# Will this change to a Trainium2 kernel pass its check?

The kernel runs 3 model parts in a row (t5enc, olmod, granited) on the 8 cores of one Trainium2 chip. It is written with Tile and Bass and kept as a source tree under src/, which a build step joins into one file. The check builds it, runs it in the instruction-level simulator with the race detector on, and compares the outputs with a reference. The source before the change passes.

## The change

~~~diff
--- a/src/olmod/plan.py
+++ b/src/olmod/plan.py
@@ -1,4 +1,4 @@
-from src.common.arena import Ring
+from src.common.arena import Ring, Zone
 from src.common.base import BF16, F32, KIB, N_CORES, bytes_of
 from src.common.exchange import Block
 from src.common.memory import ALIGN
@@ -26,6 +26,7 @@
     L.kt_new, L.r_qk = e("kt_new", [NG, GP, SG]), e("r_qk", [2, B], F32)
     L.v_new = spare("v_new", [NG, HD])
     masks(L, a.zone("h", 512))
+    softmax(L, Zone(a, ring[0], ring[2]))
     late_tiles(L, a.zone("f"))
     L.tp, L.ps = a.banks("olmod transposes"), a.banks("olmod")
 def early_rows(L, z):
@@ -52,13 +53,14 @@
     L.perm_f, L.perm = z("perm_f", [NR, NT, GP], F32), z("perm", [NR, NT, GP])
     L.cols = z("cols", [6], F32)
     L.eps = z("eps", [1], F32)
+def softmax(L, z):
+    L.mx, L.shift, L.sums = z("mx", [5], F32), z("shift", [1], F32), z("sums", [5], F32)
+    L.e, L.et = z("e", [NJ1 * 128]), z("et", [NJ1, PAIRS])
+    L.den, L.rden = z("den", [1], F32), z("rden", [PAIRS], F32)
 def late_tiles(L, z):
     sent = lambda name, width, dtype: aligned(L, z, name, [B, width], dtype)
     L.a_mine, L.b_mine = sent("a_mine", NL, BF16), sent("b_mine", ROW, F32)
     L.z_mine, L.d_mine = sent("z_mine", D, BF16), sent("d_mine", ROW, F32)
-    L.mx, L.shift, L.sums = z("mx", [5], F32), z("shift", [1], F32), z("sums", [5], F32)
-    L.e, L.et = z("e", [NJ1 * 128]), z("et", [NJ1, PAIRS])
-    L.den, L.rden = z("den", [1], F32), z("rden", [PAIRS], F32)
     L.mixt = z("mixt", [HL, B])
     L.mt_all, L.x1t = z("mt_all", [DC, B]), z("x1t", [DC, B])
     L.gains = z("gains", [2, NL], parts=B)
--- a/src/olmod/qkv.py
+++ b/src/olmod/qkv.py
@@ -8,7 +8,8 @@
 def transpose_x(L):
     ps = L.tp.tile([128, 1024], BF16, "tp")
     bank = blocks(ps, DC, B), ps[:, : DC * B]
-    transposed(L.nc, L.xt[:].rearrange("p c b -> p (c b)"), every(L.xn, DC), L.const.ident[:B, :B], bank)
+    out = L.xt[:].rearrange("p c b -> p (c b)")
+    transposed(L.nc, out, every(L.xn, DC), L.const.ident[:B, :B], bank, 1)
 def weight(L, n):
     return L.wqkv[n][:].rearrange("p (c n) -> p c n", c=DC)
 def project_qk(L):
--- a/src/schedule.py
+++ b/src/schedule.py
@@ -20,7 +20,7 @@
 """
 FEED_FORWARD = """
     F01 X2 F02 F03 X3 O4 O5 X4 F04 X5 olmod.allocate olmod.load_qkv G1 olmod.rows G2
-    olmod.load_keys:2 D0 G3 olmod.load_keys:4 D1 I0 olmod.x W0 G4 olmod.load_keys:5 olmod.turn_x
+    olmod.load_keys:2 D0 G3 olmod.load_keys:4 D1 I0 olmod.x W0 olmod.turn_x G4 olmod.load_keys:5
     I1 W1 olmod.queries G5 olmod.squares olmod.load_keys:7 olmod.load_values:9 olmod.masks
     olmod.tables olmod.rotation D2 D3 olmod.rotate D4 olmod.new_values D5 olmod.no_keys
     olmod.place_values olmod.load_keys:12 W2 W3 olmod.load_values:12 W4 W5 olmod.load_output
--- a/src/t5enc/plan.py
+++ b/src/t5enc/plan.py
@@ -49,6 +49,7 @@
     L.ssx, L.rstd, L.split = z("ssx", [NT], F32), z("rstd", [NT], F32), z("split", [2 * NT])
     L.nmax = z("nmax", [2 * 2 * NT], F32)
     L.rinv = z("rinv", [NT, HEADS], F32)
+    z.next = z.hi - 32
     L.mhalf = z("mhalf", [1], F32)
 def feed_forward(L, z, sums):
     L.outp = [z(f"outp{n}", [2, DC]) for n in range(2)]
~~~

## Review

The diff moves seven softmax tiles of olmod into a Zone over ring[0] to ring[2], moves olmod.turn_x earlier, passes an extra argument 1 to transposed, and pins mhalf at the end of a t5enc zone. What does the allocation in src/olmod/plan.py look like around these tiles?

~~~text
$ cat -n src/olmod/plan.py | sed -n '1,80p'
1	from src.common.arena import Ring
2	from src.common.base import BF16, F32, KIB, N_CORES, bytes_of
3	from src.common.exchange import Block
4	from src.common.memory import ALIGN
5	from src.olmod.config import (
6	    B, D, DC, FH, FL, GP, HC, HD, HL, NG, NJ, NJ1, NL, NR, NT, PAIRS, SG,
7	)
8	from src.olmod.rows import ROW
9	W = 8 * KIB
10	GROUP = 4 * KIB
11	KT = NJ * 128 * 2
12	def allocate(L):
13	    a = L.arena
14	    L.v_dram = L.nc.dram_tensor("v_new_rows", [B, NL], BF16)
15	    first, b, c, d, e = (a.zone(z) for z in "abcde")
16	    L.at_w = first.slots(W, 3)
17	    early_rows(L, first)
18	    keys, tail = b.slots(GROUP, 6), c.slots(GROUP, 5)
19	    assert c.next == d.next, "zone d follows c"
20	    L.at_keys = [*keys, d.take(GROUP), *tail]
21	    L.at_values = [*d.slots(GROUP, 9), *e.slots(GROUP, 3)]
22	    L.at_gate_up = [*keys[::2], *L.at_w[1:], tail[0], tail[2], tail[4]]
23	    landings(L, e)
24	    ring, spare = e.slots(KT, 4), a.zone("g")
25	    L.kt_ring = Ring(a.tile, [*ring, *spare.slots(KT, 2)])
26	    L.kt_new, L.r_qk = e("kt_new", [NG, GP, SG]), e("r_qk", [2, B], F32)
27	    L.v_new = spare("v_new", [NG, HD])
28	    masks(L, a.zone("h", 512))
29	    late_tiles(L, a.zone("f"))
30	    L.tp, L.ps = a.banks("olmod transposes"), a.banks("olmod")
31	def early_rows(L, z):
32	    L.xn = z("xn", [D], parts=B)
33	    L.row_b, L.row_g = z("row_b", [6, 128], parts=1), z("row_g", [2, NL], parts=1)
34	    L.rot = z("rot", [128], F32)
35	    L.xt = z("xt", [DC, B])
36	    L.sq = z("sq", [2 * HL, B])
37	    L.ss_mine = z("ss_mine", [2 * B], F32, parts=1)
38	    L.at_vn, L.at_qt = z.next, z.next + 2 * NL
39	    L.qkg, L.qk_rot = z("qkg", [2 * HL, B], F32), z("qk_rot", [2 * HL, B], F32)
40	def aligned(L, z, name, shape, dtype):
41	    return L.arena.tile(name, shape, dtype, z.take(-(-bytes_of(shape[1:], dtype) // ALIGN) * ALIGN))
42	def landings(L, z):
43	    tile = lambda name, width, dtype: aligned(L, z, name, [B, N_CORES, width], dtype)
44	    L.a_all, L.b_all = tile("a_all", NL, BF16), tile("b_all", ROW, F32)
45	    L.z_all, L.d_all = tile("z_all", NL, BF16), tile("d_all", ROW, F32)
46	    every = (L.a_all, L.b_all, L.z_all, L.d_all)
47	    L.block = Block([t[:] for t in every], len(every))
48	def masks(L, z):
49	    L.mask_a = z("mask_a", [NT, GP])
50	    L.qm = z("qm", [NR, NT, 32])
51	    L.mask_b = z("mask_b", [5, GP, SG])
52	    L.perm_f, L.perm = z("perm_f", [NR, NT, GP], F32), z("perm", [NR, NT, GP])
53	    L.cols = z("cols", [6], F32)
54	    L.eps = z("eps", [1], F32)
55	def late_tiles(L, z):
56	    sent = lambda name, width, dtype: aligned(L, z, name, [B, width], dtype)
57	    L.a_mine, L.b_mine = sent("a_mine", NL, BF16), sent("b_mine", ROW, F32)
58	    L.z_mine, L.d_mine = sent("z_mine", D, BF16), sent("d_mine", ROW, F32)
59	    L.mx, L.shift, L.sums = z("mx", [5], F32), z("shift", [1], F32), z("sums", [5], F32)
60	    L.e, L.et = z("e", [NJ1 * 128]), z("et", [NJ1, PAIRS])
61	    L.den, L.rden = z("den", [1], F32), z("rden", [PAIRS], F32)
62	    L.mixt = z("mixt", [HL, B])
63	    L.mt_all, L.x1t = z("mt_all", [DC, B]), z("x1t", [DC, B])
64	    L.gains = z("gains", [2, NL], parts=B)
65	    L.ss_a, L.r_a, L.diag = z("ss_a", [1], F32, B), z("r_a", [1], F32, B), z("diag", [B], parts=B)
66	    L.junk = [z(f"junk{n}", [128], parts=B) for n in range(2)]
67	    L.hid = [z(f"hid{k}", [HC], parts=B) for k in range(2)]
68	    L.hidt = [z(f"hidt{k}", [FH, B]) for k in range(2)]
69	    L.ss_m = z("ss_m", [1], F32, B)
70	def results(L):
71	    tile, at = L.arena.tile, L.at_values
72	    L.x1n = tile("x1n", [B, N_CORES, NL], F32, at[9])
73	    L.res = tile("res", [B, D], BF16, at[11])
74	    L.sg = tile("sg", [B, 2, FL // 2], F32, at[8])
~~~

The softmax tiles stood in zone f after d_mine; the change puts them over kt_ring slots 0 and 1, up to ring[2], so the ring's reuse decides whether they collide with keys. How do Zone, Ring and arena.tile place tiles that share bytes?

~~~text
$ cat -n src/common/arena.py | sed -n '1,80p'
1	from concourse import bass
2	from src.common.base import BF16, F32, P, bytes_of
3	from src.common.memory import ALIGN, BANK, BANKS, ZONES
4	class Arena:
5	    def __init__(self, sbuf, psum):
6	        self.sbuf, self.psum = sbuf, psum
7	        self.zones, at = {}, 0
8	        for name, size in ZONES:
9	            assert size % ALIGN == 0 or name == ZONES[-1][0], name
10	            self.zones[name] = (at, at + size)
11	            at += size
12	    def tile(self, name, shape, dtype, at):
13	        align = None if at % ALIGN else ALIGN
14	        return self.sbuf.tile(shape, dtype, name=name, offset=at, align_bytes=align)
15	    def zone(self, name, skip=0):
16	        lo, hi = self.zones[name]
17	        return Zone(self, lo + skip, hi)
18	    def bank(self, name, shape, dtype, n):
19	        return self.psum.tile(shape, dtype, name=name, offset=BANK * n)
20	    def banks(self, stage):
21	        return Ring(self.bank, BANKS[stage])
22	    def fixed(self, stage, columns=BANK // 4):
23	        return [self.bank(f"bank{n}", [P, columns], F32, n) for n in BANKS[stage]]
24	class Zone:
25	    def __init__(self, arena, lo, hi):
26	        self.arena, self.next, self.hi = arena, lo, hi
27	    def take(self, size):
28	        at = self.next
29	        self.next += -(-size // 32) * 32
30	        assert self.next <= self.hi, f"{self.next - self.hi} bytes too many"
31	        return at
32	    def __call__(self, name, shape, dtype=BF16, parts=P):
33	        return self.arena.tile(name, [parts, *shape], dtype, self.take(bytes_of(shape, dtype)))
34	    def slots(self, size, n):
35	        return [self.take(size) for _ in range(n)]
36	    def ring(self, shape, dtype=BF16, n=2):
37	        return Ring(self.arena.tile, self.slots(bytes_of(shape, dtype), n))
38	class Ring:
39	    def __init__(self, make, places):
40	        self.make, self.places, self.turn = make, list(places), 0
41	    def tile(self, shape, dtype, name):
42	        place = self.places[self.turn % len(self.places)]
43	        self.turn += 1
44	        return self.make(name, shape, dtype, place)
45	    def bank(self, name="bank"):
46	        return self.tile([P, BANK // 4], F32, name)
47	def cut(tile, offset, shape, dtype=BF16):
48	    flat = tile[:, offset // 2 : (offset + bytes_of(shape, dtype)) // 2]
49	    if dtype != BF16:
50	        flat = flat.bitcast(dtype)
51	    names = "abcd"[: len(shape)]
52	    if len(shape) == 1:
53	        return flat
54	    return flat.rearrange(f"p ({' '.join(names)}) -> p {' '.join(names)}", **dict(zip(names[1:], shape[1:])))
55	def backwards(ap):
56	    *outer, (step, n) = ap.ap
57	    return bass.AP(ap.tensor, ap.offset + (n - 1) * step, [*outer, [-step, n]])
~~~

Where do olmod.x, olmod.turn_x, W0, G4 and the key steps stand in the schedule?

~~~text
$ cat -n src/schedule.py | sed -n '1,80p'
1	from src.common.handover import keep_rows
2	from src.common.order import see_all
3	from src.common.script import Runner
4	from src.granited import steps as granited
5	from src.granited.config import B as GRANITED_ROWS
6	from src.olmod import steps as olmod
7	from src.olmod.config import B as OLMOD_ROWS
8	from src.t5enc import plan
9	from src.t5enc import steps as t5enc
10	START = """
11	    B6 T0 U0 B1 T1 U1 B1 K0 T2 R0 K1 E0 R1 U2 E1 T3 K2 R2 E2 U3 T4 K3 R3 U4 E3 T5 K4 R4 K5 E4 U5
12	    R5 E5 Q0 V0
13	"""
14	ATTENTION = """
15	    S0 Q2 S1 Q1 P0 V5 S2 V1 P1 V4 S3 V3 P2 S4 V2 P3 S5 A0 Q3 A1 N0 P4 M0 A2 P5 S6 Q4 S7 A3 N1
16	    Q5 P6 M1 S8 A4 Y0 P7 A5 S9 N2 O0 P8 A6 X0 S10 H1 A7 M2 N3 P9 S11 O1
17	"""
18	LAST_ATTENTION = """
19	    A8 M3 A9 N4 P10 Y3 P11 X1 M4 A10 A11 F00 N5 O2 O3 M5
20	"""
21	FEED_FORWARD = """
22	    F01 X2 F02 F03 X3 O4 O5 X4 F04 X5 olmod.allocate olmod.load_qkv G1 olmod.rows G2
23	    olmod.load_keys:2 D0 G3 olmod.load_keys:4 D1 I0 olmod.x W0 G4 olmod.load_keys:5 olmod.turn_x
24	    I1 W1 olmod.queries G5 olmod.squares olmod.load_keys:7 olmod.load_values:9 olmod.masks
25	    olmod.tables olmod.rotation D2 D3 olmod.rotate D4 olmod.new_values D5 olmod.no_keys
26	    olmod.place_values olmod.load_keys:12 W2 W3 olmod.load_values:12 W4 W5 olmod.load_output
27	"""
28	OLMOD = """
29	    keys load_gate_up values load_down granited.allocate mix granited.vectors
30	    granited.load_early granited.constants output granited.own_gains granited.rope residual hidden down settle sum
31	    result
32	"""
33	GRANITED = """
34	    x load:0 tables first_x keys:0,0,1,2 project:0 attend:0 out:0
35	    load:1 mlp:0 tables keys:1,0 down:0 next:1 keys:1,1,2,3 project:1 attend:1 out:1
36	    load:2 mlp:1 tables keys:2,0 down:1 next:2 keys:2,1,2,3 project:2 attend:2 out:2
37	    mlp:2 down:2
38	"""
39	def program(kit, t5, ol, gr):
40	    ex, arena = kit.ex, kit.arena
41	    run = Runner({
42	        "t5enc": t5enc.steps(t5),
43	        "olmod": olmod.steps(ol) | {"x": lambda: keep_rows(kit.nc, plan.out_rows(t5, OLMOD_ROWS), ol.xn[:])},
44	        "granited": granited.steps(gr) | {"x": lambda: granited.take_x(gr, ol.res[0:GRANITED_ROWS, :])},
45	    })
46	    t5enc.open_layer(t5)
47	    ol.ss_all = plan.next_landing(t5, 2 * OLMOD_ROWS)
48	    run("t5enc", START)
49	    t5enc.late_constants(t5)
50	    with ex.block(plan.block(t5)):
51	        plan.attention_banks(t5)
52	        run("t5enc", ATTENTION)
53	        t5.ring = arena.banks("t5enc last attention")
54	        run("t5enc", LAST_ATTENTION)
55	        t5.ring = arena.banks("t5enc ffn")
56	        run("t5enc", FEED_FORWARD)
57	    with ex.block(ol.block):
58	        run("olmod", OLMOD)
59	    with ex.block(gr.block):
60	        run("granited", GRANITED)
61	        see_all(kit.tc, kit.nc.sync, kit.stream.log, ex.log)
62	        run("granited", "finish")
~~~

The last changed site pins mhalf at z.hi minus 32 in t5enc. Which zone is that and what else lies in it?

~~~text
$ cat -n src/t5enc/plan.py | sed -n '1,80p'
1	from src.common.arena import cut
2	from src.common.base import F32, KIB, N_CORES, P
3	from src.common.exchange import Block
4	from src.t5enc.config import (
5	    DC, DH, FC, HEADS, KT_D, N_HID, N_PB, N_PT, N_SN, N_XY, NF, NT, SSQ_GROUPS, STRIP, T, D,
6	)
7	WK_O, XT_O, WQ_O, WV_O = 0, 8 * KIB, 32 * KIB, 40 * KIB
8	MIX_O = 0
9	HID_O = (24 * KIB, 34 * KIB, 0, 10 * KIB)
10	XYRAW_O = 44 * KIB
11	LAND = 48 * KIB
12	SN_O = 0
13	PB_O = SN_O + N_SN * T * 4
14	PT_O = PB_O + N_PB * T * 2
15	OUT_O = 0
16	JUNK_O = PT_O
17	SCRATCH = PT_O + N_PT * T * 2
18	def allocate(L):
19	    a = L.arena
20	    e, f = a.zone("e"), a.zone("f")
21	    L.land, L.scratch = e("land", [LAND // 2]), f("scratch", [SCRATCH // 2])
22	    L.w_qkv = [cut(L.land, o, [KT_D, DC]) for o in (WQ_O, WK_O, WV_O)]
23	    L.xt, L.xyraw = cut(L.land, XT_O, [KT_D, T]), cut(L.land, XYRAW_O, [2, T])
24	    L.junk = cut(L.scratch, JUNK_O, [D])
25	    x, xy = a.zone("b"), a.zone("b")
26	    L.x = [x(f"x{i}", [D]) for i in range(NT)]
27	    L.xy = [xy(f"xy{i}", [16 * P]) for i in range(NT)]
28	    weights, down = a.zone("d"), a.zone("c")
29	    L.w_g, L.w_u = weights("w_g", [KT_D, FC]), weights("w_u", [KT_D, FC])
30	    L.w_d = down("w_d", [8 * NF, DC])
31	    attention(L, a.zone("a"))
32	    strips, ffn = a.zone("g"), a.zone("g")
33	    L.bias = [strips(f"bias{h}", [STRIP]) for h in range(HEADS)]
34	    feed_forward(L, ffn, a.zone("h"))
35	def attention(L, z):
36	    L.w_o = z("w_o", [KT_D, DC])
37	    L.qt, L.kt = z("qt", [2, T]), z("kt", [2, T])
38	    L.rb = z("rb", [T], F32)
39	    L.xs, L.xres = z("xs", [NT, DC]), z("xres", [2, T])
40	    L.mixq = [z(f"mixq{n}", [DC]) for n in range(2)]
41	    L.mixt = [z(f"mixt{n}", [2 * P]) for n in range(2)]
42	    L.xyp = [z(f"xyp{n}", [2 * P]) for n in range(N_XY)]
43	    L.sq = [z(f"sq{n}", [2 * P]) for n in range(N_XY)]
44	    L.ssqcol = [z(f"ssqcol{n}", [32]) for n in range(2)]
45	    L.ssqrow = [z(f"ssqrow{n}", [32 * len(group)]) for n, group in enumerate(SSQ_GROUPS)]
46	    L.v = z("v", [NT, HEADS, DH + 1])
47	    L.flip = z("flip", [P])
48	    L.g_a, L.g_af, L.g_m = z("g_a", [KT_D]), z("g_af", [KT_D], F32), z("g_m", [2])
49	    L.ssx, L.rstd, L.split = z("ssx", [NT], F32), z("rstd", [NT], F32), z("split", [2 * NT])
50	    L.nmax = z("nmax", [2 * 2 * NT], F32)
51	    L.rinv = z("rinv", [NT, HEADS], F32)
52	    L.mhalf = z("mhalf", [1], F32)
53	def feed_forward(L, z, sums):
54	    L.outp = [z(f"outp{n}", [2, DC]) for n in range(2)]
55	    L.hid = [z(f"hid{n}", [NF * P]) for n in range(3)]
56	    L.gu = [z(f"gu{n}", [2 * P]) for n in range(3)]
57	    L.gl = [z(f"gl{n}", [P]) for n in range(3)]
58	    L.rb2 = [z(f"rb2_{n}", [P], F32) for n in range(2)]
59	    L.sst = [z(f"sst{n}", [8 * 32]) for n in range(2)]
60	    L.ssq2, L.rstd2, L.split2 = z("ssq2", [8 * NT], F32), z("rstd2", [NT], F32), z("split2", [2 * NT])
61	    L.ssq = [sums(f"ssq_in{n}", [8 * 32 * len(group)]) for n, group in enumerate(SSQ_GROUPS)]
62	    L.colf, L.rowf = sums("colf", [32], F32), sums("rowf", [32], F32)
63	def attention_banks(L):
64	    a = L.arena
65	    L.pt_bank, (L.o_bank,), L.s = a.fixed("t5enc exps"), a.fixed("t5enc products"), a.fixed("t5enc scores", 1024)
66	    L.ring = a.banks("t5enc attention")
67	def block(L):
68	    free = [L.land[:, 0 : XT_O // 2], L.scratch[:, SCRATCH // 2 - 16 :]]
69	    outs = NT - N_HID + N_HID // 2
70	    return Block([*free, *(t[:] for t in (*L.xy, *L.ssq))], 3 * NT + outs + len(SSQ_GROUPS) + 1)
71	def next_landing(L, n):
72	    return cut(L.ssq[0], 0, [n], F32)[0:N_CORES]
73	def mix_view(L, i):
74	    return cut(L.land, MIX_O + 4 * KIB * i, [8, 2 * P])
75	def xy_view(L, i):
76	    return L.xy[i][:].rearrange("p (r c) -> p r c", r=8)
77	def hid_view(L, i):
78	    return cut(L.land, HID_O[i % N_HID], [8, NF * P])
79	def out_view(L, i):
80	    return cut(L.scratch, OUT_O + 4 * KIB * i, [8, DC])
~~~

A Zone takes offsets in turn and makes tiles at them, and mhalf goes to the last 32 bytes of zone a; the old address follows rinv. What are the ZONES sizes and ALIGN?

~~~text
$ cat -n src/common/memory.py | sed -n '1,70p'
1	ALIGN = 256
2	ZONES = (
3	    ("shared", 2560),
4	    ("a", 35584),
5	    ("b", 24576),
6	    ("c", 20480),
7	    ("d", 40960),
8	    ("e", 49152),
9	    ("f", 24576),
10	    ("g", 11264),
11	    ("h", 3328),
12	)
13	BANK = 2048
14	BANKS = {
15	    "t5enc start": (3, 4, 5, 6, 7, 0, 1, 2),
16	    "t5enc exps": (0, 1),
17	    "t5enc products": (2,),
18	    "t5enc attention": (3,),
19	    "t5enc scores": (4, 6),
20	    "t5enc last attention": (4, 5, 6, 7, 3),
21	    "t5enc ffn": (0, 1, 2, 3, 4, 5, 6, 7),
22	    "olmod transposes": (5, 6, 7),
23	    "olmod": (0, 3, 4, 1, 2),
24	    "granited keys": (5, 6, 7, 4),
25	    "granited": (0, 1, 2, 3),
26	}
~~~

The schedule and zone code do not yet show how the tiles are used. Where in src do the moved softmax tiles, kt_ring, kt_new and mhalf get used?

~~~text
$ grep -rnE 'L\.(mx|shift|sums|e|et|den|rden|kt_ring|mhalf|kt_new)\b' src
src/olmod/attn.py:8:    L.kt[g] = kt = L.kt_ring.tile([128, NJ, 128], BF16, "kt")
src/olmod/attn.py:26:            cols = L.kt[g][:, 4 * k : 4 * k + 4, :] if k < 4 else L.kt_new[:, g]
src/olmod/attn.py:29:    minus_max(L.nc, L.shift[:], [ps[:] for ps in L.ps_s], SCALE, L.mx[:])
src/olmod/attn.py:31:        e = L.e[:, 512 * k : 512 * k + (512 if k < 4 else 128)]
src/olmod/attn.py:32:        exps(L.nc, e, ps[:], L.shift[:], SCALE, L.sums[:, k : k + 1])
src/olmod/attn.py:38:        transposed(L.nc, L.et[:, j0:j1, :], blocks(L.e, NJ1)[j0:j1], perm, bank)
src/olmod/attn.py:40:    inverse(L.nc, L.den[:], L.sums[:])
src/olmod/attn.py:42:    column_to_rows(L.nc, ps[:], [L.den[:]], L.perm_f[:].rearrange("p s t i -> p (s t i)"))
src/olmod/attn.py:43:    L.nc.vector.tensor_copy(L.rden[:], ps[:])
src/olmod/attn.py:49:    accumulate(L.nc, L.ps_mix[:, cols], [(v[j], L.et[:, j, cols]) for j in range(NJ1)])
src/olmod/attn.py:52:    times(L.nc, L.mixt[:], by_head(L.ps_mix), by_head(L.rden))
src/olmod/consts.py:20:    L.nc.gpsimd.memset(L.kt_new[:], 0.0)
src/olmod/plan.py:25:    L.kt_ring = Ring(a.tile, [*ring, *spare.slots(KT, 2)])
src/olmod/plan.py:26:    L.kt_new, L.r_qk = e("kt_new", [NG, GP, SG]), e("r_qk", [2, B], F32)
src/olmod/plan.py:59:    L.mx, L.shift, L.sums = z("mx", [5], F32), z("shift", [1], F32), z("sums", [5], F32)
src/olmod/plan.py:60:    L.e, L.et = z("e", [NJ1 * 128]), z("et", [NJ1, PAIRS])
src/olmod/plan.py:61:    L.den, L.rden = z("den", [1], F32), z("rden", [PAIRS], F32)
src/olmod/qkv.py:58:    new = L.kt_new[:].rearrange("p g i s -> p (g i) s")[:, :, 0].rearrange("p (b h) -> p b h", h=HL)
src/granited/plan.py:14:    L.kt_ring = Ring(L.arena.tile, [g.take(KT), f.take(KT)])
src/granited/qkv.py:8:    L.kt = L.kt_ring.tile([128, 16, KTW], BF16, "kt")
src/t5enc/stats.py:7:    by_pow(L.nc, rstd, ssq, RMS_EPS, D, L.mhalf[:, 0:1])
src/t5enc/plan.py:52:    L.mhalf = z("mhalf", [1], F32)
src/t5enc/steps.py:17:    nc.gpsimd.memset(L.mhalf[:], -0.5)
~~~

turn_x moves ahead of G4 and load_keys:5 in the schedule. What do transpose_x, project_qk and the neighbouring steps in qkv.py read and write?

~~~text
$ cat -n src/olmod/qkv.py | sed -n '1,75p'
1	from src.common.base import BF16, F32, N_CORES
2	from src.common.evacuate import times, transposed
3	from src.common.exchange import ONE_ROW
4	from src.common.layout import blocks, every
5	from src.common.matmul import accumulate, side_by_side
6	from src.common.norms import by_exp, row_sums, squares
7	from src.olmod.config import B, D, DC, GP, HD, HL, NG, NL, NR, NT, SG
8	def transpose_x(L):
9	    ps = L.tp.tile([128, 1024], BF16, "tp")
10	    bank = blocks(ps, DC, B), ps[:, : DC * B]
11	    transposed(L.nc, L.xt[:].rearrange("p c b -> p (c b)"), every(L.xn, DC), L.const.ident[:B, :B], bank)
12	def weight(L, n):
13	    return L.wqkv[n][:].rearrange("p (c n) -> p c n", c=DC)
14	def project_qk(L):
15	    L.ps_qk = L.ps.tile([128, 2 * HL, B], F32, "ps_qk")
16	    for t in range(2):
17	        w = weight(L, t)
18	        for h in range(HL):
19	            pairs = [(w[:, c, h * HD : (h + 1) * HD], L.xt[:, c, :]) for c in range(DC)]
20	            accumulate(L.nc, L.ps_qk[:, HL * t + h, :], pairs)
21	    squares(L.nc, L.sq[:], L.ps_qk[:])
22	def send_squares(L):
23	    ps_ss = L.ps.tile([1, 2, B], F32, "ps_ss")
24	    row_sums(L.nc, ps_ss[:], L.const.ones[:, 0:1], [L.sq[:, h::HL, :] for h in range(HL)])
25	    L.nc.vector.tensor_copy(L.ss_mine[:], ps_ss[:].rearrange("o t b -> o (t b)"))
26	    L.ex.gather("ss", L.ss_all, L.ss_mine[:], ONE_ROW)
27	def rotate_qk(L):
28	    times(L.nc, L.qkg[:], L.ps_qk[:], L.gqk.unsqueeze(2).to_broadcast([128, 2 * HL, B]))
29	    ps = L.tp.tile([128, 2 * HL, B], F32, "ps_rot")
30	    L.nc.tensor.matmul(ps[:], L.rot[:], L.qkg[:], start=True, stop=True)
31	    L.nc.scalar.copy(L.qk_rot[:], ps[:])
32	def project_v(L):
33	    nc, wv = L.nc, weight(L, 2)
34	    L.vn = L.arena.tile("vn", [B, NL], BF16, L.at_vn)
35	    ps_v = L.tp.tile([128, NL], F32, "ps_v")
36	    halves = [(slice(64 * n, 64 * n + B), slice(HD * n, HD * (n + 1))) for n in range(HL)]
37	    side_by_side(
38	        nc, [ps_v[rows, cols] for rows, cols in halves], lambda c, n: (L.xt[:, c, :], wv[:, c, halves[n][1]]), range(DC)
39	    )
40	    for rows, cols in halves:
41	        nc.scalar.copy(L.vn[:, cols], ps_v[rows, cols])
42	def place_v(L):
43	    nc = L.nc
44	    nc.gpsimd.dma_start(out=L.v_dram[:, :], in_=L.vn[:])
45	    src = L.v_dram.rearrange("b n -> (b n)").rearrange("(g i e) -> i g e", g=NG, i=GP)
46	    nc.gpsimd.dma_start(out=L.v_new[0:128:SG, :, :], in_=src)
47	def finish_qk(L):
48	    nc, r = L.nc, L.r_qk
49	    L.qt = L.arena.tile("qt", [HD, B, HL], BF16, L.at_qt)
50	    ps_t = L.tp.tile([128, 2, B], F32, "ps_t")
51	    row_sums(nc, ps_t[:].rearrange("p t b -> p (t b)"), L.const.ones_f[:N_CORES, :], [L.ss_all])
52	    by_exp(nc, r[:], ps_t[:], L.eps[:], D)
53	    per_head = [r[:, t, :].unsqueeze(2).to_broadcast([128, B, HL]) for t in range(2)]
54	    times(nc, L.qt[:], L.qk_rot[:, 0:HL, :].rearrange("p h b -> p b h"), per_head[0])
55	    q = L.qt[:].rearrange("p b h -> p (b h)").rearrange("p (s t i) -> p s t i", s=NR, t=NT)
56	    for s in range(NR):
57	        nc.vector.tensor_copy(L.qm[:, s, :, GP * s : GP * (s + 1)], q[:, s])
58	    new = L.kt_new[:].rearrange("p g i s -> p (g i) s")[:, :, 0].rearrange("p (b h) -> p b h", h=HL)
59	    times(nc, new, L.qk_rot[:, HL : 2 * HL, :].rearrange("p h b -> p b h"), per_head[1])
~~~

Tiles are placed at fixed offsets; olmod/attn.py lines 8 to 52 use both kt_ring and the softmax tiles. In which order are kt tiles made and read against e, et, shift, sums, den and rden?

~~~text
$ cat -n src/olmod/attn.py | sed -n '1,60p'
1	from src.common.base import BF16, F32
2	from src.common.evacuate import times, transposed
3	from src.common.layout import blocks
4	from src.common.matmul import accumulate, column_to_rows
5	from src.common.softmax import exps, inverse, minus_max
6	from src.olmod.config import B, GP, HD, HL, NG, NJ, NJ1, NR, NT, PAIRS, SCALE
7	def keys_transpose(L, g):
8	    L.kt[g] = kt = L.kt_ring.tile([128, NJ, 128], BF16, "kt")
9	    n, keys = 4 if g == NG - 1 else 8, blocks(L.kc[g], NJ, HD)
10	    for k, j0 in enumerate(range(0, NJ, n)):
11	        ps = L.tp.tile([128, n, 128], BF16, "tp")
12	        bank = [ps[:, j, :] for j in range(n)], ps[:]
13	        transposed(L.nc, kt[:, j0 : j0 + n, :], keys[j0 : j0 + n], L.const.ident[:], bank, k)
14	def open_scores(L):
15	    L.ps_s = [L.ps.tile([128, 512 if k < 4 else 128], F32, "ps_s") for k in range(5)]
16	    a = L.mask_a[:].rearrange("p s i -> p (s i)")
17	    for k, ps in enumerate(L.ps_s):
18	        b = L.mask_b[:, :4] if k < 4 else L.mask_b[:, 4:]
19	        for t in range(NT):
20	            L.nc.tensor.matmul(ps[32 * t : 32 * t + 32, :], a, b, start=True, stop=False)
21	def scores(L, rnd):
22	    last = rnd == NR - 1
23	    for k, ps in enumerate(L.ps_s):
24	        for t in range(NT):
25	            g = NT * rnd + t
26	            cols = L.kt[g][:, 4 * k : 4 * k + 4, :] if k < 4 else L.kt_new[:, g]
27	            L.nc.tensor.matmul(ps[32 * t : 32 * t + 32, :], L.qm[:, rnd, t, :], cols, start=False, stop=last)
28	def softmax(L):
29	    minus_max(L.nc, L.shift[:], [ps[:] for ps in L.ps_s], SCALE, L.mx[:])
30	    for k, ps in enumerate(L.ps_s):
31	        e = L.e[:, 512 * k : 512 * k + (512 if k < 4 else 128)]
32	        exps(L.nc, e, ps[:], L.shift[:], SCALE, L.sums[:, k : k + 1])
33	def transpose_weights(L):
34	    perm = L.perm[:].rearrange("p s t i -> p (s t i)")
35	    for j0, j1 in ((0, 8), (8, NJ1)):
36	        ps = L.tp.tile([128, j1 - j0, PAIRS], BF16, "tp")
37	        bank = [ps[:, j, :] for j in range(j1 - j0)], ps[:]
38	        transposed(L.nc, L.et[:, j0:j1, :], blocks(L.e, NJ1)[j0:j1], perm, bank)
39	def denominators(L):
40	    inverse(L.nc, L.den[:], L.sums[:])
41	    ps = L.ps.tile([128, PAIRS], F32, "ps_den")
42	    column_to_rows(L.nc, ps[:], [L.den[:]], L.perm_f[:].rearrange("p s t i -> p (s t i)"))
43	    L.nc.vector.tensor_copy(L.rden[:], ps[:])
44	def weighted_values(L, g):
45	    if g == 0:
46	        L.ps_mix = L.ps.tile([128, PAIRS], F32, "ps_mix")
47	    cols = slice(g * GP, (g + 1) * GP)
48	    v = [*blocks(L.vc[g], NJ, HD), L.v_new[:, g, :]]
49	    accumulate(L.nc, L.ps_mix[:, cols], [(v[j], L.et[:, j, cols]) for j in range(NJ1)])
50	def mix_to_rows(L):
51	    by_head = lambda t: t[:].rearrange("p (b h) -> p h b", h=HL)
52	    times(L.nc, L.mixt[:], by_head(L.ps_mix), by_head(L.rden))
53	    ps = L.tp.tile([B, HL, HD], BF16, "tp")
54	    bank = [ps[:, h, :] for h in range(HL)], ps[:].rearrange("b h e -> b (h e)")
55	    transposed(L.nc, L.a_mine[:], [L.mixt[:, h, :] for h in range(HL)], L.const.ident[:], bank)
56	    L.ex.gather("a", L.a_all[:], L.a_mine[:])
~~~

The steps that call those functions are not shown yet. In what order does olmod/steps.py run them?

~~~text
$ cat -n src/olmod/steps.py | sed -n '1,80p'
1	from src.common.base import BF16
2	from src.common.constants import LN_EXP, SILU, preload
3	from src.common.matmul import idle
4	from src.olmod import attn, consts, down, loads, mlp, plan, qkv, residual
5	from src.olmod.config import AHEAD, DC, EPS, FH, NG, NT, WARM_A, WARM_B, WARM_X, WARM_Z
6	def warm(L, n, behind=None):
7	    idle(L.nc, L.tp.bank("ps_warm"), L.const.zeros, n, behind)
8	def tables(L):
9	    L.nc.vector.memset(L.eps[:], EPS)
10	    preload(L.nc, LN_EXP)
11	def cached_keys(L):
12	    L.kt = {}
13	    for g in range(NG):
14	        attn.keys_transpose(L, g)
15	        if g == 2:
16	            attn.open_scores(L)
17	        if g == AHEAD - 1:
18	            qkv.finish_qk(L)
19	            attn.scores(L, 0)
20	        if g == 2 * NT:
21	            attn.scores(L, 1)
22	    attn.scores(L, 2)
23	def cached_values(L):
24	    attn.softmax(L)
25	    attn.transpose_weights(L)
26	    for g in range(NG):
27	        attn.weighted_values(L, g)
28	        if g == 3:
29	            attn.denominators(L)
30	def mix(L):
31	    attn.mix_to_rows(L)
32	    consts.gains(L)
33	    warm(L, WARM_A)
34	def output(L):
35	    residual.output_projection(L)
36	    residual.residual_on_pe(L)
37	def first_residual(L):
38	    warm(L, WARM_B)
39	    warm(L, WARM_X, L.b_all[:].bitcast(BF16)[:, 0, :8])
40	    residual.first_residual(L)
41	def hidden(L):
42	    preload(L.nc, SILU)
43	    residual.first_residual_rows(L)
44	    mlp.gate_up(L, 0, range(DC))
45	    mlp.silu_product(L, 0)
46	    mlp.gate_up(L, 1, range(DC // 2))
47	    mlp.transpose_hidden(L, 0)
48	    mlp.gate_up(L, 1, range(DC // 2, DC))
49	    mlp.silu_product(L, 1)
50	    preload(L.nc, LN_EXP)
51	    down.down(L, range(3))
52	    mlp.transpose_hidden(L, 1)
53	    down.down(L, range(3, FH))
54	def settle(L):
55	    L.ex.settle(L.ss_mine, L.a_mine, L.b_mine, L.z_mine)
56	    warm(L, WARM_Z)
57	def steps(L):
58	    return {
59	        "rows": lambda: loads.rows(L),
60	        "load_qkv": lambda: loads.qkv(L),
61	        "load_keys": lambda n: loads.keys(L, n),
62	        "load_values": lambda n: loads.values(L, n),
63	        "load_output": lambda: loads.output(L),
64	        "load_gate_up": lambda: loads.gate_up(L),
65	        "load_down": lambda: loads.down(L),
66	        "allocate": lambda: plan.allocate(L),
67	        "tables": lambda: tables(L),
68	        "masks": lambda: consts.masks(L),
69	        "turn_x": lambda: qkv.transpose_x(L),
70	        "queries": lambda: qkv.project_qk(L),
71	        "squares": lambda: qkv.send_squares(L),
72	        "rotation": lambda: consts.rotation_matrix(L),
73	        "rotate": lambda: qkv.rotate_qk(L),
74	        "new_values": lambda: qkv.project_v(L),
75	        "place_values": lambda: qkv.place_v(L),
76	        "no_keys": lambda: consts.no_keys(L),
77	        "keys": lambda: cached_keys(L),
78	        "values": lambda: cached_values(L),
79	        "mix": lambda: mix(L),
80	        "output": lambda: output(L),
~~~

KT, NG, NJ and the row counts set the offsets. What are the values of NG, NJ and the row counts in olmod/config.py?

~~~text
$ cat -n src/olmod/config.py | sed -n '1,50p'
1	from src.common.base import EVERY, KIB
2	B = 48
3	D = 2048
4	DC = D // 128
5	HL, HD = 2, 128
6	S = 256
7	NL = HL * HD
8	FL = 1024
9	FB = FL // 128
10	FH, HC = FB // 2, FL // 2
11	GU = 2
12	PAIRED = [slice(at + f, at + 256, 2) for at in (0, 256) for f in range(2)]
13	HIDDEN = (PAIRED, [*PAIRED[:2], slice(256, 384), slice(384, 512)])
14	PAIRS = B * HL
15	GP = 8
16	NG = PAIRS // GP
17	SG = 128 // GP
18	NJ = S // SG
19	NJ1 = NJ + 1
20	EPS = 1e-06
21	SCALE = 0.088388348
22	NT = 4
23	NR = NG // NT
24	NEG = -(2.0**100)
25	AHEAD = 4
26	WARM_A, WARM_B, WARM_Z, WARM_X = 28, 27, 12, 3
27	EARLY, SHORT, LANES, PIECE = 4, 512, 5, 2 * KIB
28	SPEC = {
29	    "w_q": (None, EVERY),
30	    "w_k": (None, EVERY),
31	    "w_v": (None, EVERY),
32	    "g_qn": (EVERY,),
33	    "g_kn": (EVERY,),
34	    "k_past": (None, EVERY, None, None),
35	    "v_past": (None, EVERY, None, None),
36	    "w_o": (None, EVERY),
37	    "g_a2": (EVERY,),
38	    "w_gate": (None, EVERY),
39	    "w_up": (None, EVERY),
40	    "w_down": (EVERY, None),
41	    "g_m2": (EVERY,),
42	}
~~~

Values: NJ=16, NG=12, ring of 6, so slots 0 and 1 serve kt 0, 6 and 1, 7, and scores round 2 reads kt 8 to 11. With the zone-a terms, xt lies at 31744 to 33280 and qk_rot at 34816 to 35584, over the new mhalf at 35552. mhalf is read in t5enc/stats.py line 7. Which functions of stats.py lead to that read?

~~~text
$ cat -n src/t5enc/stats.py | sed -n '1,50p'
1	from src.common.base import ALU, P
2	from src.common.matmul import column_to_rows
3	from src.common.norms import by_pow, two_summands
4	from src.t5enc.config import D, RMS_EPS
5	from src.t5enc.plan import ssq_view
6	def rstd_of(L, ssq, rstd, split=None):
7	    by_pow(L.nc, rstd, ssq, RMS_EPS, D, L.mhalf[:, 0:1])
8	    if split is not None:
9	        two_summands(L.nc.gpsimd, split[:, 0:1], split[:, 1:2], rstd)
10	def row_broadcast(L, split, out_row):
11	    bank = L.ring.bank()
12	    column_to_rows(L.nc, bank[:, 0:P], [split[:, n : n + 1] for n in range(2)], L.const.ident[:])
13	    L.nc.vector.tensor_copy(out_row, bank[:, 0:P])
14	def rows_of(L, col, out_rows):
15	    L.nc.vector.transpose(L.rowf[:], col[:])
16	    for q in range(4):
17	        L.nc.gpsimd.partition_broadcast(
18	            out_rows[:, 32 * q : 32 * q + 32], L.rowf[32 * q : 32 * q + 1, :], channels=P
19	        )
20	def ffn_columns(L, i):
21	    L.nc.vector.transpose(L.sst[i % 2][:].rearrange("p (r c) -> p r c", r=8), ssq_view(L, i))
22	def ffn_stats(L, i):
23	    part, n = L.sst[i % 2][:].rearrange("p (r c) -> p c r", r=8)[:, 0, :], 8
24	    while n > 1:
25	        n //= 2
26	        total = L.ssq2[:, 8 * i + n : 8 * i + 2 * n]
27	        L.nc.gpsimd.tensor_tensor(total, part[:, 0:n], part[:, n : 2 * n], ALU.add)
28	        part = total
29	    if i < 2:
30	        rstd_of(L, part, L.rstd2[:, i : i + 1], L.split2[:, 2 * i : 2 * i + 2])
31	    else:
32	        rstd_of(L, part, L.colf[:, 0:1])
33	def ffn_row(L, i):
34	    row_broadcast(L, L.split2[:, 2 * i : 2 * i + 2], L.rb2[i % 2][:])
35	def ffn_row_on_pool(L, i):
36	    rows_of(L, L.colf, L.rb2[i % 2])
~~~

rstd_of in stats.py reads mhalf, and ffn_stats calls it. What do the feed-forward steps G, D, I, W and F do, and in which order do they read mhalf?

~~~text
$ cat -n src/t5enc/steps.py | sed -n '78,135p'
78	def feed_forward_steps(L):
79	    later = [lambda: None]
80	    def up(i, j):
81	        if j == 0:
82	            stats.ffn_columns(L, 0)
83	            stats.ffn_stats(L, 0)
84	        activate, gate = ffn.ffn_up(L, i, j)
85	        if j == 0:
86	            stats.ffn_row(L, 0)
87	        later.pop()()
88	        activate()
89	        later.append(gate)
90	        if j == 2:
91	            stats.ffn_columns(L, 1)
92	            stats.ffn_stats(L, 1)
93	        if j == NF - 1:
94	            later.pop()()
95	            ffn.send_hid(L, i)
96	    def unit(i):
97	        if i == 1:
98	            stats.ffn_row(L, i)
99	        ffn.ffn_unit(L, i)
100	        if i + 1 < NT:
101	            stats.ffn_stats(L, i + 1)
102	        if i == 2:
103	            L.ex.arrive(("xy", NT - 1), [L.xy[NT - 1][:]], hold=True)
104	        ffn.send_hid(L, i)
105	        if i + 1 < NT:
106	            stats.ffn_row_on_pool(L, i + 1)
107	    def project(i):
108	        down.down(L, i)
109	        down.send_out(L, i)
110	    return {
111	        "F": lambda ij: up(*divmod(ij, 10)),
112	        "G": unit,
113	        "D": project,
114	        "I": lambda i: down.arrive_out(L, i),
115	        "W": lambda i: down.store_out(L, i),
116	    }
117	def steps(L):
118	    return start_steps(L) | attention_steps(L) | feed_forward_steps(L)
~~~

mhalf is last read in G4 (unit calls ffn_stats only for i+1 below NT), while qk_rot, its new neighbour, is first written in rotate on line 25. Does the check on the changed kernel pass?

## Verdict

1. The change alters three things: softmax tiles go onto kt_ring slots 0 and 1, turn_x runs before G4 with an extra argument 1 to transposed, and mhalf moves to the end of zone a.
2. Softmax size: 32+32+32+4352+3264+32+384=8128 bytes, within 2*4096. Slots 0 and 1 serve kt 0, 1, 6, 7, last read in scores round 1 (attn.py 25, steps.py 20); round 2 reads kt 8 to 11 in slots 2 to 5.
3. G4's ffn_stats is the last reader of mhalf. New mhalf, 35552, lies under qk_rot (34816 to 35584), first written in rotate, after G4.
4. The heaviest risk is mhalf under qk_rot; it comes out ordered.

Forecast: passes.

## The check

~~~text
tile_stack_t5enc_olmod_granited.py: 50 modules, 2207 lines
Relative error of output 0 in the simulator: 4.385e-03
Relative error of output 1 in the simulator: 6.640e-03
Relative error of output 2 in the simulator: 7.488e-03
1 passed
~~~

## What the pass rests on

The check passed with relative errors 4.385e-03, 6.640e-03 and 7.488e-03, so the forecast held, though the pass does not show why. The place of mhalf likely carries it: turn_x now precedes G4, whose ffn_stats still reads mhalf. What does the check report when mhalf goes back behind rinv while turn_x stays early?

The line that sets z.next to z.hi - 32 keeps mhalf out of xt's bytes. Without it mhalf starts at 32992 in zone a, inside xt's 31744 to 33280. turn_x's scalar copy into xt then has to wait for the last use of mhalf, which is ffn_stats in G4, a later step. The scalar engine also has G4's gelu behind that copy, and G4's banks include the one the copy reads. Tile's scheduler should likely find a cycle at the build.

~~~diff
--- a/src/t5enc/plan.py
+++ b/src/t5enc/plan.py
@@ -49,7 +49,6 @@
     L.ssx, L.rstd, L.split = z("ssx", [NT], F32), z("rstd", [NT], F32), z("split", [2 * NT])
     L.nmax = z("nmax", [2 * 2 * NT], F32)
     L.rinv = z("rinv", [NT, HEADS], F32)
-    z.next = z.hi - 32
     L.mhalf = z("mhalf", [1], F32)
 def feed_forward(L, z, sums):
     L.outp = [z(f"outp{n}", [2, DC]) for n in range(2)]
~~~

A deadlock at the build is likely: Tile's scheduler should report a tile slot wait, with xt waiting for the release of mhalf, whose last reader in G4 stands behind turn_x. The cores should never run.

~~~text
tile_stack_t5enc_olmod_granited.py: 50 modules, 2206 lines
E   concourse.bass_interp.DeadlockException: Deadlock detected!
E   Tile k_past4_3085 (needed by I-8240, InstRemoteWaitInc from src/common/stream.py:26) is waiting for a slot of tag 'offset=54528 bytes=4096 bufs=1 align_bytes=256' of pool 'sbuf' (bufs=1); all of that tag's slots are held by xy4_119.
E   Tile bank_2868 (needed by I-8221, InstRemoteWaitInc from src/t5enc/ffn.py:41) is waiting for a slot of tag 'offset=10240 bytes=2048 bufs=1 align_bytes=32' of pool 'psum' (bufs=1); all of that tag's slots are held by tp_2849.
E   Tile xt_1951 (needed by I-2866, InstTensorCopy from src/common/evacuate.py:19) is waiting for a slot of tag 'offset=34304 bytes=1536 bufs=1 align_bytes=256' of pool 'sbuf' (bufs=1); live tiles on the bytes of that tag's free slots: mhalf_156.
E   If the tiles on a line above must be live at the same time, raise bufs= for their tag or give some of them another tag.
E   If tiles on the same bytes must be live at the same time, give one of them other bytes, for example with offset= or a larger ring window.
Core 0 deadlocked waiting for tile slot k_past4_3085 (space=SB, bytes=524288, tag=Some("offset=54528 bytes=4096 bufs=1 align_bytes=256_sbuf_95")) in I-8240
Core 0 deadlocked waiting for tile slot bank_2868 (space=PSUM, bytes=262144, tag=Some("offset=10240 bytes=2048 bufs=1 align_bytes=32_psum_98")) in I-8221
Core 0 deadlocked waiting for tile slot xt_1951 (space=SB, bytes=196608, tag=Some("offset=34304 bytes=1536 bufs=1 align_bytes=256_sbuf_95")) in I-2866
(cores stuck: [0]; every core's waits and its program are in check.log)
1 failed
~~~

## Why

In src/t5enc/plan.py, the line `z.next = z.hi - 32` puts mhalf at the end of zone a, off the bytes of xt. The step turn_x, which writes xt, now stands before G4, whose ffn_stats still reads mhalf. With that line the check passed. With it alone removed, Tile's scheduler reported a deadlock at the build: the copy into xt waited on bytes held by mhalf, and a bank needed from src/t5enc/ffn.py:41 waited on a slot held by a tp tile. The runs do not isolate the moved softmax tiles or the copy's engine. In these runs, the build stopped when turn_x stood before G4 and xt shared bytes with mhalf; the check passed with turn_x after G4 on shared bytes, and with turn_x before G4 on separate bytes.

Read before the verdict: src/olmod/plan.py:1-80, src/common/arena.py:1-80, src/schedule.py:1-80, src/t5enc/plan.py:1-80, src/common/memory.py:1-70, src/olmod/qkv.py:1-75, src/olmod/attn.py:1-60, src/olmod/steps.py:1-80, src/olmod/config.py:1-50, src/t5enc/stats.py:1-50, src/t5enc/steps.py:78-135.
